# Will this change to a Trainium2 kernel pass its check?

The kernel runs 3 model parts in a row (gpt2xl, stablelm, starcoder3) on the 8 cores of one Trainium2 chip. It is written with Tile and Bass and kept as a source tree under src/, which a build step joins into one file. The check builds it, runs it in the instruction-level simulator with the race detector on, and compares the outputs with a reference. The source before the change passes.

## The change

~~~diff
--- a/src/gpt2xl/attention.py
+++ b/src/gpt2xl/attention.py
@@ -5,8 +5,7 @@
 from src.gpt2xl.config import DH, HEADS, HW
 BANK_KEYS = 512
 def head(core, h):
-    low, high = slice(0, DH), slice(DH, 2 * DH)
-    return ((core.sb("qk0")[low, :], core.sb("k0")[:]), (core.sb("qk0")[high, :], core.sb("k21")[high, :]), (core.sb("qk1")[low, :], core.sb("k21")[low, :]))[h]
+    return core.sb(f"q{h}"), core.sb("k01" if h < 2 else "k2")
 def scores(core, i, h, bank):
     nc, n = core.nc, (i + 1) * P
     q, k = head(core, h)
--- a/src/gpt2xl/head24.py
+++ b/src/gpt2xl/head24.py
@@ -2,7 +2,7 @@
 from src.common.cost import act, dve, product
 from src.common.softmax import weights
 from src.common.weave import On, Side, Take
-from src.gpt2xl.config import A, B, DH, KT, krows
+from src.gpt2xl.config import A, B, DH, KT
 BANK_KEYS = 512
 def project(core, c):
     nc, g, w, n = core.nc, core.vec["gh"], core.sb("w24"), c.own
@@ -14,8 +14,7 @@
     acc = core.ps(bank, [P, n])
     yield On("pe", KT * product(n))
     for k in range(KT):
-        r = krows(k)
-        nc.tensor.matmul(acc[:], lhsT=w[0:r, k, 0:P], rhs=own[0:r, k, :], start=k == 0, stop=k == KT - 1)
+        nc.tensor.matmul(acc[:], lhsT=w[:, k, 0:P], rhs=own[:, k, :], start=k == 0, stop=k == KT - 1)
     yield Side("dve", dve(n))
     nc.vector.tensor_scalar(qk[:], acc[:], g.col("qk24"), core.sb("qscale")[:, 1:2], ALU.add, ALU.mult)
     core.give(bank)
@@ -23,8 +22,7 @@
     acc = core.ps(bank, [n, DH])
     yield On("pe", KT * product(DH))
     for k in range(KT):
-        r = krows(k)
-        nc.tensor.matmul(acc[:], lhsT=own[0:r, k, :], rhs=w[0:r, k, P : P + DH], start=k == 0, stop=k == KT - 1)
+        nc.tensor.matmul(acc[:], lhsT=own[:, k, :], rhs=w[:, k, P : P + DH], start=k == 0, stop=k == KT - 1)
     yield On("dve", dve(DH))
     nc.vector.tensor_copy(out=v[:], in_=acc[:])
     core.give(bank)
@@ -60,7 +58,7 @@
     yield On("pe", len(blocks) * product(DH))
     for j, (x, r, _) in enumerate(blocks):
         nc.tensor.matmul(mix[:], lhsT=pt[0 : x.own, j, :], rhs=core.sb(f"v24_{x.name}")[:, r, :], start=j == 0, stop=j == len(blocks) - 1)
-    out, outT = core.sb(f"mix24_{c.name}", [n, DH]), core.sb(f"mix24T_{c.name}", [DH, n])
+    out, outT = core.sb(f"mix24_{c.name}", [n, DH]), core.sb(f"mix24T_{c.name}")
     yield On("dve", 150 + dve(DH))
     nc.vector.reciprocal(sm[:, 4:5], sm[:, 4:5])
     nc.vector.tensor_scalar(out[:], mix[:], sm[:, 4:5], None, ALU.mult)
@@ -70,6 +68,6 @@
     yield On("pe", product(P))
     nc.tensor.transpose(t[:], out[:], core.consts.ident[0:n, 0:n])
     yield On("dve", dve(n))
-    nc.vector.tensor_scalar(outT[:], t[:], g.col("v24", 0, DH), None, ALU.add)
+    nc.vector.tensor_scalar(outT[0:DH, :], t[:], g.col("v24", 0, DH), None, ALU.add)
     core.give(bank)
 
--- a/src/gpt2xl/loads.py
+++ b/src/gpt2xl/loads.py
@@ -23,7 +23,11 @@
     pool.memset(table[DH:P, 1::2], 1.0)
     pool.tensor_copy(out=core.sb("parity", [P, 1], F32)[:], in_=table[:, core.own("gpsimd", 1)])
 def clear(core):
-    core.nc.vector.memset(core.sb("wo", [P, KT, DP])[:, :, D:DP], 0.0)
+    wo = core.sb("wo", [P, KT, DP])
+    core.nc.vector.memset(wo[:, :, D:DP], 0.0)
+    core.nc.vector.memset(wo[DH:P, KT - 1, 0:D], 0.0)
+    for c in (A, B):
+        core.nc.vector.memset(core.sb(f"mix24T_{c.name}", [P, c.own])[DH:P, :], 0.0)
     for name in ("x_own", *(f"xn{i}" for i in range(4))):
         core.nc.gpsimd.memset(core.sb(name, [96 if name == "x_own" else P, DP])[:, D:DP], 0.0)
 def rows(core, tiles):
@@ -41,7 +45,7 @@
 def query_vectors(core):
     q, k = (given(core)[f"b_{n}"][core.own("scalar", HW)] for n in "qk")
     core.vec["gq"] = Vectors(core, "gq", [
-        ("qk0", 1, [(0, 0, q[0:P])]), ("qk1", 1, [(0, 0, q[P:HW]), (0, DH, k[0:DH])]), ("qk2", 1, [(0, 0, k[DH:HW])]),
+        ("qk0", 1, [(0, 0, q[0:P])]), ("qk1", 1, [(0, 0, k[0:P])]), ("qk2", 1, [(0, 0, q[P:HW]), (0, DH, k[P:HW])]),
     ], core.nc.scalar, core.nc.vector)
 def head_vectors(core):
     v = given(core)
@@ -56,12 +60,14 @@
     core.vec["g2"] = Vectors(core, "g2", [(n, FT if n == "b_up" else KT, split(v[n], P)) for n in ("g_m", "b_m", "b_up", "b_down")], core.nc.gpsimd)
 def queries_keys(core):
     nc, w = core.nc, core.sb("wqk", [P, KT, 2 * HW])
+    for t in (w, core.sb("wv", [P, KT, HW]), core.sb("w24", [P, KT, HW])):
+        nc.gpsimd.memset(t[LAST:P, KT - 1, :], 0.0)
     for i, n in enumerate("qk"):
         tiles_in(lambda out, in_: nc.sync.dma_start(out=out, in_=in_), w[:, :, i * HW : (i + 1) * HW], core.ins[f"{LAYER}w_{n}"][:, core.own("sync", HW)])
 def values(core):
-    tiles_in(lambda out, in_: core.nc.sync.dma_start(out=out, in_=in_), core.sb("wv", [P, KT, HW])[:], core.ins[LAYER + "w_v"][:, core.own("sync", HW)])
+    tiles_in(lambda out, in_: core.nc.sync.dma_start(out=out, in_=in_), core.sb("wv")[:], core.ins[LAYER + "w_v"][:, core.own("sync", HW)])
 def head24(core, n):
-    i, w24 = "qkv".index(n), core.sb("w24", [P, KT, HW])
+    i, w24 = "qkv".index(n), core.sb("w24")
     tiles_in(lambda out, in_: core.nc.sync.dma_start(out=out, in_=in_), w24[:, :, i * DH : (i + 1) * DH], core.ins[f"{LAYER}w_{n}"][:, HEADS * 8 * DH : D])
 def outputs(core):
     wo, src, quarter = core.sb("wo"), core.ins[LAYER + "w_o"], D // 4
@@ -75,9 +81,12 @@
     return core.stream.load(tile, [main, (tile[0:last, full, 0:cols], src[full * P : full * P + last, :])], urgent)
 def mlp(core):
     up = core.sb("wup", [P, KT, F])
+    core.nc.vector.memset(up[LAST:P, KT - 1, :], 0.0)
     return mlp_part(core, up, "w_up", KT - 1, F, LAST, True)
 def mlp_down(core):
     dn = core.sb("wdn", [P, FT, DP])
     core.nc.vector.memset(dn[:, :, D:DP], 0.0)
+    for rows in (slice(F % P, 2 * (F % P)), slice(2 * (F % P), P)):
+        core.nc.vector.memset(dn[rows, FT - 1, 0:D], 0.0)
     return mlp_part(core, dn, "w_down", FT - 1, D, F % P, False)
 
--- a/src/gpt2xl/mlp.py
+++ b/src/gpt2xl/mlp.py
@@ -3,7 +3,7 @@
 from src.common.gemm import gemm
 from src.common.norm import norm
 from src.common.weave import Either, Gap, On, Side, Wait
-from src.gpt2xl.config import A, B, EPS, FT, KT, LAST, frows, krows
+from src.gpt2xl.config import A, B, EPS, FLAST, FT, KT, LAST, frows
 from src.gpt2xl.qkv import tokens_of
 GELU_SET = "gelu_apprx_tanh_and_others"
 def norm2(core, c):
@@ -21,6 +21,9 @@
 def up(core, c, late):
     nc, g, h, w = core.nc, core.vec["g2"], tokens_of(core, "h2", c), core.sb("wup")
     hid = core.sb(f"hid_{c.name}", [P, FT, c.n])
+    yield On("dve", 400)
+    for rows in (slice(FLAST, 2 * FLAST), slice(2 * FLAST, P)):
+        nc.vector.memset(hid[rows, FT - 1, :], 0.0)
     def gelu(m, src):
         r = frows(m)
         core.use_table(GELU_SET)
@@ -33,7 +36,7 @@
             yield Side("act", act(c.n))
             gelu(m, ps)
         core.give(bank)
-    yield from gemm(core, c.banks, FT, KT, c.n, lambda m, k: w[0 : krows(k), k, m * P : m * P + frows(m)], lambda k: h[0 : krows(k), :, k, :], evacuate, frows)
+    yield from gemm(core, c.banks, FT, KT, c.n, lambda m, k: w[:, k, m * P : m * P + frows(m)], lambda k: h[:, :, k, :], evacuate, frows)
     if late:
         for i in B.tiles:
             yield Wait(f"soft{i}")
@@ -52,8 +55,8 @@
             core.copy(engine, to[:, :, m, :], ps.rearrange("p (s t) -> p s t", t=c.own))
             core.give(bank)
         def lhsT(m, k, first=first):
-            return w[0 : frows(k), k, (first + m) * P : (first + m + 1) * P]
-        yield from gemm(core, c.banks, last - first, FT, c.n, lhsT, lambda k: hid[0 : frows(k), k, :], evacuate)
+            return w[:, k, (first + m) * P : (first + m + 1) * P]
+        yield from gemm(core, c.banks, last - first, FT, c.n, lhsT, lambda k: hid[:, k, :], evacuate)
         core.weave.done[f"made{part}_{c.name}"] = core.weave.now
         yield Gap(dve(c.n))
         name = f"part{part}_{c.name}"
--- a/src/gpt2xl/oproj.py
+++ b/src/gpt2xl/oproj.py
@@ -1,13 +1,12 @@
 from src.common.core import ALU, BANK, F32, P
 from src.common.cost import dve, product
 from src.common.weave import On, Take
-from src.gpt2xl.config import DH, KT
+from src.gpt2xl.config import KT
 def passes(core, c):
     got = core.sb(f"got_{c.name}")[:].rearrange("p (r two) (j t) -> p r two j t", two=2, j=2)
     thirds = core.sb(f"thirds_{c.name}", [P, 4, c.own])
     core.nc.vector.tensor_tensor(thirds[:], got[:, :, 0, 1, :], got[:, :, 1, 1, :], ALU.add)
-    out = [(P, r, got[:, r // 2, r % 2, 0, :]) for r in range(8)] + [(P, 8 + r, thirds[:, r, :]) for r in range(4)]
-    return out + [(DH, 12, core.sb(f"mix24T_{c.name}")[:])]
+    return [*((r, got[:, r // 2, r % 2, 0, :]) for r in range(8)), *((8 + r, thirds[:, r, :]) for r in range(4)), (12, core.sb(f"mix24T_{c.name}")[:])]
 def project(core, c):
     nc, w, n = core.nc, core.sb("wo"), c.own
     x2, res = core.sb(f"x2_{c.name}", [P, KT, n], F32), core.sb("xres")
@@ -16,11 +15,11 @@
     for first in range(0, KT, each):
         bank = yield Take(c.banks)
         open_sums.append((range(first, min(KT, first + each)), bank, core.ps(bank, [P, each, n])))
-    for i, (rows, tile, mix) in enumerate(todo):
+    for i, (tile, mix) in enumerate(todo):
         for tiles, _, acc in open_sums:
             yield On("pe", len(tiles) * product(n))
             for m in tiles:
-                lhsT = w[0:rows, tile, m * P : (m + 1) * P]
+                lhsT = w[:, tile, m * P : (m + 1) * P]
                 nc.tensor.matmul(acc[:, m - tiles[0], :], lhsT=lhsT, rhs=mix, start=not i and m == tiles[0], stop=i == len(todo) - 1, skip_group_check=True)
     for tiles, bank, acc in open_sums:
         at = slice(tiles[0], tiles[-1] + 1)
--- a/src/gpt2xl/plan.py
+++ b/src/gpt2xl/plan.py
@@ -6,7 +6,7 @@
     "wo": (KT * DP * 2, "start", "o_b"), "wup": (KT * F * 2, "ld_mlp", "up_b"), "wdn": (FT * DP * 2, "ld_mlp", "down_b"),
     "x_own": (DP * 2, "start", "own"), "xres": (KT * 96 * 4, "own", "o_b"),
     "h1_a": (KT * A.n * 2, "ln1", "a_in"), "h1_b": (KT * B.n * 2, "ln1_b", "b_in"),
-    "qk0": (T * 2, "qkv_a", "attn_b"), "qk1": (T * 2, "qkv_a", "attn_b"), "qk2": (T * 2, "qkv_a", "attn_b"), "k0": (T * 2, "qkv_a", "attn_b"), "k21": (T * 2, "qkv_a", "attn_b"),
+    "q0": (T * 2, "start", "attn_b"), "q1": (T * 2, "start", "attn_b"), "q2": (T * 2, "start", "attn_b"), "k01": (T * 2, "qkv_a", "attn_b"), "k2": (T * 2, "qkv_a", "attn_b"),
     "v": (6 * HW * 2, "qkv_a", "attn_b"),
     "gap": ((7 * B.own + B.n) * 4, "start", "attn_a"), "parities": (32, "start", "attn_a"),
     "k24_a": (A.n * 2, "start", "mix24_b"), "v24_a": (8 * 64 * 2, "start", "mix24_b"), "k24_b": (B.n * 2, "start", "mix24_b"), "v24_b": (8 * 64 * 2, "start", "mix24_b"),
@@ -32,7 +32,7 @@
         f"h1own_{n}": (own, f"h24_{n}", f"h24_{n}"), f"qk24_{n}": (2 * c.own, f"h24_{n}", f"mix24_{n}"), f"v24o_{n}": (128, f"h24_{n}", f"mix24_{n}"),
         f"mask24_{n}": (2 * c.n, "start", f"mix24_{n}"), f"p24_{n}": (2 * (c.first + c.n), f"mix24_{n}", f"mix24_{n}"),
         f"pt24_{n}": (16 * c.own * 2, f"mix24_{n}", f"mix24_{n}"), f"sm24_{n}": (32, f"mix24_{n}", f"mix24_{n}"), f"mix24_{n}": (128, f"mix24_{n}", f"mix24_{n}"),
-        f"mix24T_{n}": (2 * c.own, f"mix24_{n}", f"o_{n}"), f"mixT_{n}": (2 * c.n * 2, f"attn_{n}", f"o_{n}"),
+        f"mix24T_{n}": (2 * c.own, "start", f"o_{n}"), f"mixT_{n}": (2 * c.n * 2, f"attn_{n}", f"o_{n}"),
         f"x2_{n}": (2 * own, f"o_{n}", f"down_{n}"), f"thirds_{n}": (4 * c.own * 2, f"o_{n}", f"o_{n}"), f"c_{n}": (2 * own, norm, norm), f"sq_{n}": (2 * own, norm, norm),
         f"st_{n}": (3 * c.own * 4, norm, norm), f"h2own_{n}": (own, norm, f"up_{n}"),
         f"hid_{n}": (FT * c.n * 2, f"up_{n}", f"down_{n}"), 
--- a/src/gpt2xl/qkv.py
+++ b/src/gpt2xl/qkv.py
@@ -1,46 +1,55 @@
 from src.common.core import ACT, ALU, F32, P
 from src.common.cost import act, copies, dve, product
-from src.common.gemm import gemm
+from src.common.gemm import BURST
 from src.common.weave import Either, On, Take
-from src.gpt2xl.config import DH, HW, KT, SCALE, T, krows
+from src.gpt2xl.config import DH, HW, KT, SCALE, T
 def tokens_of(core, name, c):
     return core.sb(f"{name}_{c.name}")[:].rearrange("p r (k t) -> p r k t", t=c.own)
+LOW, HIGH, ALL = slice(0, DH), slice(DH, P), slice(0, P)
 def first_scales(core):
     s = core.sb("qscale", [P, 6], F32)
-    core.nc.vector.memset(s[:, 0:2], SCALE)
-    core.nc.vector.memset(s[DH:P, 1:2], 1.0)
-    core.nc.vector.memset(s[:, 2:3], 1.0)
+    for rows, m, scale in ((ALL, 0, SCALE), (ALL, 1, 1.0), (LOW, 2, SCALE), (HIGH, 2, 1.0)):
+        core.nc.vector.memset(s[rows, m : m + 1], scale)
+    for h, zeros in enumerate((HIGH, LOW, HIGH)):
+        core.nc.vector.memset(core.sb(f"q{h}", [P, T])[zeros, :], 0.0)
 def scales(core):
     s = core.sb("qscale")
     yield On("dve", 200)
     core.nc.vector.tensor_tensor(s[:, 3:6], core.vec["gq"].cols[:, 0:3], s[:, 0:3], ALU.mult)
-def read(core, engine, m, out, ps):
+def read(core, engine, m, rows, out, ps):
     s = core.sb("qscale")
+    bias, scale = s[rows, 3 + m : 4 + m], s[rows, m : m + 1]
     if engine == "act":
-        core.nc.scalar.activation(out, ps, ACT.Identity, bias=s[:, 3 + m : 4 + m], scale=s[:, m : m + 1])
+        core.nc.scalar.activation(out, ps, ACT.Identity, bias=bias, scale=scale)
     else:
-        core.nc.vector.tensor_scalar(out, ps, s[:, m : m + 1], s[:, 3 + m : 4 + m], ALU.mult, ALU.add)
+        core.nc.vector.tensor_scalar(out, ps, scale, bias, ALU.mult, ALU.add)
 def queries_keys(core, c, tiles):
     nc, g, w, h, first, n = core.nc, core.vec["gq"], core.sb("wqk"), core.sb(f"h1_{c.name}"), tiles[0] * P, len(tiles) * P
-    dst = [core.sb(f"qk{m}", [P, T]) for m in range(3)]
-    at, own = slice(first, first + n), slice(first - c.first, first - c.first + n)
-    def evacuate(m, ps, bank):
+    k01, k2 = core.sb("k01", [P, T]), core.sb("k2", [P, T])
+    at, own, each = slice(first, first + n), slice(first - c.first, first - c.first + n), max(1, int(BURST / product(n)))
+    for m, parts in enumerate((((ALL, 0, P),), ((ALL, HW, P),), ((LOW, P, DH), (HIGH, HW + P, DH)))):
+        bank = yield Take(c.banks)
+        acc = core.ps(bank, [P, n])
+        for start in range(0, KT, each):
+            last = min(KT, start + each)
+            yield On("pe", (last - start) * product(n))
+            for k in range(start, last):
+                for rows, col, wide in parts:
+                    nc.tensor.matmul(acc[rows, :], lhsT=w[:, k, col : col + wide], rhs=h[:, k, own], start=k == 0, stop=k == KT - 1)
         if g.cols is None:
             yield from g.turn()
             yield from scales(core)
-        engine = yield Either({"dve": dve(n), "act": act(n) + 90}, side=m < 2)
-        read(core, engine, m, dst[m][:, at], ps)
+        for rows, out in (((LOW, core.sb("q0")), (HIGH, core.sb("q1"))), ((ALL, k01),), ((HIGH, k2), (LOW, core.sb("q2"))))[m]:
+            engine = yield Either({"dve": dve(n), "act": act(n) + 90}, side=m < 2)
+            read(core, engine, m, rows, out[rows, at], acc[rows, :])
         core.give(bank)
-    yield from gemm(core, c.banks, 3, KT, n, lambda m, k: w[0 : krows(k), k, m * P : (m + 1) * P], lambda k: h[0 : krows(k), k, own], evacuate)
-    k0, swapped = core.sb("k0", [DH, T]), core.sb("k21", [P, T])
-    for out, lhsT, rhs in ((k0, core.consts.ident[DH:P, DH:P], dst[1][DH:P, at]), (swapped, core.consts.swap[:], dst[2][:, at])):
-        bank = yield Take(c.banks)
-        ps = core.ps(bank, [P, n])[0 : out.shape[0], :]
-        yield On("pe", product(n))
-        nc.tensor.matmul(ps, lhsT=lhsT, rhs=rhs, start=True, stop=True)
-        engine = yield Either(copies(n, half=False))
-        core.copy(engine, out[:, at], ps)
-        core.give(bank)
+    bank = yield Take(c.banks)
+    ps = core.ps(bank, [P, n])[LOW, :]
+    yield On("pe", product(n) + 200)
+    nc.tensor.matmul(ps, lhsT=core.consts.ident[HIGH, HIGH], rhs=k2[HIGH, at], start=True, stop=True)
+    engine = yield Either(copies(n, half=False))
+    core.copy(engine, k2[LOW, at], ps)
+    core.give(bank)
 def values(core, c, tiles):
     nc, w, v, h = core.nc, core.sb("wv"), core.sb("v", [P, 6, HW]), core.sb(f"h1_{c.name}")
     for i in tiles:
@@ -48,8 +57,7 @@
         acc = core.ps(bank, [P, HW])
         yield On("pe", KT * product(HW))
         for k in range(KT):
-            r = krows(k)
-            nc.tensor.matmul(acc[:], lhsT=h[0:r, k, at : at + P], rhs=w[0:r, k, :], start=k == 0, stop=k == KT - 1)
+            nc.tensor.matmul(acc[:], lhsT=h[:, k, at : at + P], rhs=w[:, k, :], start=k == 0, stop=k == KT - 1)
         engine = yield Either(copies(HW, half=False))
         core.copy(engine, v[:, i, :], acc[:])
         core.give(bank)
--- a/src/stablelm/loads.py
+++ b/src/stablelm/loads.py
@@ -11,6 +11,7 @@
         yield from core.stream.load(w, [(w[:], core.ins[LAYER + key][:, :].rearrange("(k p) c -> p k c", p=P))])
 def down(core):
     w, src, full = core.sb("s_wd", [P, FT, D]), core.ins[LAYER + "w_down"], FT - 1
+    core.nc.gpsimd.memset(w[FLAST:P, full, :], 0.0)
     main = w[:, 0:full, :], src[0 : full * P, :].rearrange("(k p) c -> p k c", p=P)
     return core.stream.load(w, [main, (w[0:FLAST, full, :], src[full * P : F, :])])
 
--- a/src/stablelm/mlp.py
+++ b/src/stablelm/mlp.py
@@ -2,7 +2,7 @@
 from src.common.cost import act, dve, product
 from src.common.sections import Sections
 from src.common.weave import Gap, On, Side, Take
-from src.stablelm.config import FT, KT, OWN, OWNERS, PARTS, SUMS, TOKENS, frows
+from src.stablelm.config import FLAST, FT, KT, OWN, OWNERS, PARTS, SUMS, TOKENS, frows
 TANH_SETS = ("gelu_apprx_tanh_and_others", "exp_and_others")
 BLOCK = 4
 def gate_up(core):
@@ -10,6 +10,7 @@
     tmp = [core.sb(f"s_t{i}", [P, TOKENS], F32) for i in range(2)]
     if core.table not in TANH_SETS:
         core.use_table(TANH_SETS[0])
+    core.nc.gpsimd.memset(hid[FLAST:P, FT - 1, :], 0.0)
     sections = Sections(core, "gate_up", 4)
     for m in range(FT):
         banks = (yield Take("pairs")), (yield Take("pairs"))
@@ -68,7 +69,7 @@
         for i, acc in enumerate(banks):
             cols = slice((m + i) * P, (m + i + 1) * P)
             for k in range(FT):
-                mm = nc.tensor.matmul(acc[:], lhsT=w[0 : frows(k), k, cols], rhs=hid[0 : frows(k), k, :], start=k == 0, stop=k == FT - 1)
+                mm = nc.tensor.matmul(acc[:], lhsT=w[:, k, cols], rhs=hid[:, k, :], start=k == 0, stop=k == FT - 1)
             mm.then_inc(made, 1)
             engine, src = (nc.scalar if i % 2 else nc.vector), acc[:].rearrange("p (s t) -> p s t", t=OWN)
             engine.wait_ge(made, i + 1)
--- a/src/starcoder3/attention.py
+++ b/src/starcoder3/attention.py
@@ -40,13 +40,14 @@
     nc.vector.tensor_scalar(p, p, sm[:, 1:2], None, ALU.mult)
     yield from turn(core, p, pT)
     bank, v, vn = (yield Take("gemm")), core.sb("c_v"), core.sb("c_vn")
-    mix = core.ps(bank, [P, PAIRS, GROUP])
+    mix, rows = core.ps(bank, [P, PAIRS, GROUP]), [slice(i * GROUP, (i + 1) * GROUP) for i in range(PAIRS)]
     for i in range(PAIRS):
-        rows = slice(i * GROUP, (i + 1) * GROUP)
-        yield On("pe", (BLOCKS + 1) * product(GROUP))
+        yield On("pe", BLOCKS * product(GROUP))
         for b in range(BLOCKS):
-            nc.tensor.matmul(mix[:, i, :], lhsT=v[:, i, b * P : (b + 1) * P], rhs=pT[:, b, rows], start=b == 0, stop=False)
-        nc.tensor.matmul(mix[:, i, :], lhsT=vn[:, i, :], rhs=pT[0:1, BLOCKS, rows], start=False, stop=True)
+            nc.tensor.matmul(mix[:, i, :], lhsT=v[:, i, b * P : (b + 1) * P], rhs=pT[:, b, rows[i]], start=not i and not b, stop=False, skip_group_check=True)
+    yield On("pe", PAIRS * product(GROUP) + 200)
+    for i in range(PAIRS):
+        nc.tensor.matmul(mix[:, i, :], lhsT=vn[:, i, :], rhs=pT[0:1, BLOCKS, rows[i]], start=False, stop=i == PAIRS - 1, skip_group_check=True)
     out = core.sb("c_mix", [P, KV, GROUP, SEQS])
     yield On("dve", 400)
     for b in range(SEQS):
~~~

## Review

The change widens partition ranges to all 128 rows and adds zero fills: which source files exist, in order to find the norms that write h1 and h2, and the loads?

~~~text
$ wc -l src/*
    1 src/NAME
  206 src/build.py
   50 src/common/arena.py
   22 src/common/consts.py
   39 src/common/core.py
   14 src/common/cost.py
   45 src/common/exchange.py
   15 src/common/gemm.py
   45 src/common/norm.py
    7 src/common/sections.py
   20 src/common/softmax.py
   35 src/common/stream.py
   22 src/common/turn.py
   39 src/common/vectors.py
   19 src/common/warm.py
  123 src/common/weave.py
   85 src/gpt2xl/attention.py
   21 src/gpt2xl/config.py
   74 src/gpt2xl/head24.py
   82 src/gpt2xl/loads.py
   66 src/gpt2xl/mlp.py
   75 src/gpt2xl/norm1.py
   29 src/gpt2xl/oproj.py
   29 src/gpt2xl/output.py
   40 src/gpt2xl/plan.py
   56 src/gpt2xl/qkv.py
   32 src/links.py
   12 src/main.py
  185 src/schedule.py
    8 src/stablelm/config.py
   15 src/stablelm/loads.py
   77 src/stablelm/mlp.py
   34 src/stablelm/norm.py
   22 src/stablelm/output.py
   12 src/stablelm/plan.py
   55 src/starcoder3/attention.py
   11 src/starcoder3/config.py
   15 src/starcoder3/keys.py
   23 src/starcoder3/loads.py
   20 src/starcoder3/norm.py
   29 src/starcoder3/output.py
   15 src/starcoder3/plan.py
   62 src/starcoder3/qkv.py
 1886 total
~~~

The listing gave src/gpt2xl/norm1.py. The change now reads h1 over all 128 rows at k of KT-1. Does norm1 write rows 64 to 127 there?

~~~text
$ cat -n src/gpt2xl/norm1.py | sed -n '1,75p'
1	from src.common.core import ACT, ALU, BF16, F32, P
2	from src.common.cost import act, dve, dve_fast, product
3	from src.common.norm import rstd
4	from src.common.turn import turn_blocks
5	from src.common.weave import Either, Gap, On, Take, Wait
6	from src.gpt2xl.config import B, D, DP, EPS, KT, OWN
7	STATS = 400
8	def statistics_on_dve(core, x, st):
9	    nc, n = core.nc, D // STATS
10	    yield On("dve", n * 480 + 200)
11	    for j in range(n):
12	        nc.vector.bn_stats(out=st[:, j, :], in_=x[:, j * STATS : (j + 1) * STATS])
13	    mv = st[:, n, 0:2]
14	    nc.vector.bn_aggr(out=mv, in_=st[:, 0:n, :])
15	    yield On("act", 500)
16	    rstd(core, st[:, n, 2:3], mv[:, 1:2], 1.0, EPS)
17	    return mv[:, 0:1], st[:, n, 2:3]
18	def statistics_on_act(core, x, st, work):
19	    nc, total, less, square, scale = core.nc, *(st[:, 0, i : i + 1] for i in range(4))
20	    yield On("act", act(D) + 200)
21	    nc.scalar.activation(work, x, ACT.Identity, scale=1.0, accum_out=total)
22	    nc.scalar.mul(less, total, -1.0 / D)
23	    yield On("act", act(D) + 500)
24	    nc.scalar.activation(work, x, ACT.Square, bias=less, scale=1.0, accum_out=square)
25	    rstd(core, scale, square, 1.0 / D, EPS)
26	    return less, scale
27	def arrival(i):
28	    return (0.0, 0.0, 6500.0, 8000.0, 18500.0, 22000.0)[i]
29	def normalise(core, i, on_act, turn):
30	    nc, x = core.nc, core.sb(f"x{i}")[:, 0:D]
31	    st, xn = core.sb(f"ln1_st{turn}", [P, D // STATS + 1, 6], F32), core.sb(f"xn{turn}", [P, DP])
32	    yield Gap(max(0.0, arrival(i) - core.weave.now))
33	    mean, scale = yield from statistics_on_act(core, x, st, xn[:, 0:D]) if on_act else statistics_on_dve(core, x, st)
34	    yield On("dve", dve_fast(D))
35	    nc.vector.tensor_scalar(xn[:, 0:D], x, mean, scale, ALU.add if on_act else ALU.subtract, ALU.mult)
36	    core.weave.done[f"xn{i}"] = core.weave.now
37	def turn_pair(core, c, pair, turn):
38	    nc, g, h = core.nc, core.vec["g1"], core.sb(f"h1_{c.name}", [P, KT, c.n])
39	    at = slice((pair[0] - c.tiles[0]) * P, (pair[1] + 1 - c.tiles[0]) * P)
40	    yield from g.turn()
41	    for first in range(0, KT, 4):
42	        bank, tiles = (yield Take("four")), range(first, min(KT, first + 4))
43	        ps = core.ps(bank, [P, 4, 2 * P], BF16)
44	        yield On("pe", 2 * len(tiles) * product(P))
45	        for k in tiles:
46	            for j in range(2):
47	                nc.tensor.transpose(ps[:, k - first, j * P : (j + 1) * P], core.sb(f"xn{turn + j}")[:, k * P : (k + 1) * P], core.consts.ident[:])
48	        engine = yield Either({"act": len(tiles) * act(2 * P), "dve": len(tiles) * dve(2 * P)})
49	        for k in tiles:
50	            if engine == "act":
51	                nc.scalar.activation(h[:, k, at], ps[:, k - first, :], ACT.Identity, bias=g.col("b_a", k), scale=g.col("g_a", k))
52	            else:
53	                nc.vector.tensor_scalar(h[:, k, at], ps[:, k - first, :], g.col("g_a", k), g.col("b_a", k), ALU.mult, ALU.add)
54	        core.give(bank)
55	def norm1(core, c, on_act):
56	    w, under_way = core.weave, []
57	    for i in range(0, len(c.tiles), 2):
58	        pair, slot = (c.tiles[i], c.tiles[i + 1]), (yield Take("xn"))
59	        under_way.append((pair, slot, 2 * slot[0][1]))
60	        for j, t in enumerate(pair):
61	            w.spawn(f"norm{t}", w.within(w.current, normalise(core, t, t in on_act, 2 * slot[0][1] + j)), before="b" if c is B else "main")
62	    for pair, slot, turn in under_way:
63	        for t in pair:
64	            yield Wait(f"xn{t}")
65	        yield from turn_pair(core, c, pair, turn)
66	        core.give(slot)
67	        w.done[f"turned{pair[1]}"] = w.now
68	    yield Gap(400)
69	def residual(core):
70	    nc, g, x, res = core.nc, core.vec["gh"], core.sb("x_own"), core.sb("xres", [P, KT, OWN], F32)
71	    yield from g.turn()
72	    def evacuate(first, n, ps):
73	        yield On("dve", dve(n * OWN))
74	        nc.vector.tensor_tensor(res[:, first : first + n, :], ps, g.wide("b_o", n, first, OWN), ALU.add)
75	    yield from turn_blocks(core, "turn", KT, lambda k: x[:, k * P : (k + 1) * P], OWN, P, evacuate)
~~~

The diff showed a rewritten start flag pattern for mix with the flag on one product. Where do the docs explain the start flag, pending zero and accumulation groups, and whether the mark is per partition or per bank?

~~~text
$ grep -rnE 'pending|zero region|zero_region|start=|skip_group_check|accumulation group' docs
(library or docs, not printed)
~~~

The diff showed clear writing zeros into wo, and mlp_part passing whole tiles to the stream. How does the stream order its transfers after zero fills?

~~~text
$ cat -n src/common/stream.py | sed -n '1,35p'
1	from concourse import mybir
2	from src.common.weave import On
3	DEPTH, RINGS = 8, 2
4	ROW, PIECE = 512, 1 << 19
5	BYTES_PER_NS = 250
6	AFTER = mybir.DependencyInfo(mybir.DependencyClass.Sync, mybir.DependencyReason.DATA)
7	def pieces(out):
8	    rows, cols = 2 * out.shape[0], out.shape[-1]
9	    width = -(-cols // -(-cols // ROW))
10	    deep = max(1, PIECE // (rows * width)) if len(out.shape) == 3 else 1
11	    for k in range(0, out.shape[1] if len(out.shape) == 3 else 1, deep):
12	        for first in range(0, cols, width):
13	            at = slice(first, min(cols, first + width))
14	            yield (slice(None), slice(k, min(out.shape[1], k + deep)), at) if len(out.shape) == 3 else (slice(None), at)
15	class Stream:
16	    def __init__(self, core):
17	        self.core, self.sections = core, 0
18	        self.rings = [[core.tc.alloc_semaphore(f"stream{r}_{i}") for i in range(DEPTH)] for r in range(RINGS)]
19	    def load(self, tile, parts, urgent=False):
20	        core, sync, sent, done = self.core, self.core.nc.sync, {}, {}
21	        yield On("dma", 0.0)
22	        ring, self.sections = self.rings[self.sections % RINGS], self.sections + 1
23	        with core.tc.tile_critical(name=f"stream{self.sections}", done=done) as section:
24	            todo = [(out[at], in_[at]) for out, in_ in parts for at in pieces(out)]
25	            for turn, (out, in_) in enumerate(todo):
26	                i = turn % DEPTH
27	                if i in sent:
28	                    sync.wait_ge(ring[i], 16 * sent[i])
29	                sync.dma_start(out=out, in_=in_).then_inc(ring[i], 16)
30	                sent[i] = sent.get(i, 0) + 1
31	            done.update({(ring[i], 16 * n): [tile[:]] for i, n in sent.items()})
32	        if core.exchanged is not None and not urgent:
33	            core.tc.add_manual_dep(section, core.exchanged.ins.name, AFTER, reason="loads leave the DMA engines to the exchanges")
34	        for out, _ in todo:
35	            yield On("dma", out.nbytes() / BYTES_PER_NS)
~~~

The diff showed norm2 in src/gpt2xl/mlp.py, which imports the shared norm. Which rows does the shared norm write into its output?

~~~text
$ cat -n src/common/norm.py | sed -n '1,45p'
1	from src.common.core import ACT, ALU, AXIS, P
2	from src.common.cost import act, dve
3	from src.common.weave import On, Side, Take
4	ROOT_SET = "natural_log_exp_and_others"
5	def rstd(core, out, var, scale, eps):
6	    nc = core.nc
7	    rows = var.shape[0]
8	    core.use_table(ROOT_SET)
9	    nc.scalar.activation(out, var, ACT.Ln, bias=core.consts.eps(eps)[0:rows, :], scale=scale)
10	    nc.scalar.activation(out, out, ACT.Exp, scale=-0.5)
11	def sum_tiles(core, x, work):
12	    core.nc.vector.tensor_reduce(work, x.rearrange("p k t -> p t k"), AXIS.X, ALU.add)
13	def sum_partitions(core, bank, n, work):
14	    out = core.ps(bank, [P, n])
15	    core.nc.tensor.matmul(out[:], lhsT=core.consts.ones[:], rhs=work, start=True, stop=True)
16	    return out
17	def norm(core, x, c, sq, st, kt, last, n, eps, gain, bias, out, shape=lambda ap: ap):
18	    nc, width, once = core.nc, (kt - 1) * P + last, dve(kt * n)
19	    wide = lambda ap: ap.unsqueeze(1).to_broadcast([P, kt, n])
20	    yield On("dve", once)
21	    sum_tiles(core, x, st[:, 0, :])
22	    bank = yield Take("turn")
23	    yield On("pe", 500)
24	    total = sum_partitions(core, bank, n, st[:, 0, :])
25	    yield On("dve", once)
26	    nc.vector.scalar_tensor_tensor(c, wide(total[:]), -1.0 / width, x, ALU.mult, ALU.add)
27	    if last < P:
28	        nc.vector.memset(c[last:P, kt - 1, :], 0.0)
29	    core.give(bank)
30	    yield On("act", act(kt * n))
31	    nc.scalar.activation(sq, c, ACT.Square, scale=1.0)
32	    yield On("dve", once)
33	    sum_tiles(core, sq, st[:, 1, :])
34	    yield Side("dve", once)
35	    nc.vector.tensor_tensor(c, c, gain, ALU.mult)
36	    bank = yield Take("turn")
37	    yield On("pe", 500)
38	    total = sum_partitions(core, bank, n, st[:, 1, :])
39	    yield On("act", 2 * act(n))
40	    rstd(core, st[:, 2, :], total[:], 1.0 / width, eps)
41	    core.give(bank)
42	    yield On("dve", once)
43	    nc.vector.tensor_tensor(c, c, wide(st[:, 2, :]), ALU.mult)
44	    yield On("dve", once)
45	    nc.vector.tensor_tensor(out, shape(c), shape(bias), ALU.add)
~~~

The diff showed hid zeroed at the entry of the up stage and all rows read in up and down. Which rows of hid and h2 are written?

~~~text
$ cat -n src/gpt2xl/mlp.py | sed -n '1,66p'
1	from src.common.core import ACT, ALU, F32, P
2	from src.common.cost import act, copies, dve
3	from src.common.gemm import gemm
4	from src.common.norm import norm
5	from src.common.weave import Either, Gap, On, Side, Wait
6	from src.gpt2xl.config import A, B, EPS, FT, KT, LAST, frows, krows
7	from src.gpt2xl.qkv import tokens_of
8	GELU_SET = "gelu_apprx_tanh_and_others"
9	def norm2(core, c):
10	    nc, g, n = core.nc, core.vec["g2"], c.name
11	    yield from g.turn()
12	    x2 = core.sb(f"x2_{n}")
13	    work = [core.sb(f"{w}_{n}", [P, KT, c.own], F32)[:] for w in ("c", "sq")]
14	    st, own = core.sb(f"st_{n}", [P, 3, c.own], F32), core.sb(f"h2own_{n}", [P, KT, c.own])
15	    yield from norm(core, x2[:], *work, st, KT, LAST, c.own, EPS, g.wide("g_m", KT, 0, c.own), g.wide("b_m", KT, 0, c.own), own[:])
16	def send(core, c, alone):
17	    n, x2 = c.name, core.sb(f"x2_{c.name}")
18	    yield Side("dve", dve(KT * c.own))
19	    core.nc.vector.tensor_tensor(x2[:], x2[:], core.vec["g2"].wide("b_down", KT, 0, c.own), ALU.add)
20	    yield from core.link.gather(core.sb(f"h2_{n}")[:], core.sb(f"h2own_{n}")[:].rearrange("p k t -> p (k t)"), alone=alone, event=f"sent_h2_{n}")
21	def up(core, c, late):
22	    nc, g, h, w = core.nc, core.vec["g2"], tokens_of(core, "h2", c), core.sb("wup")
23	    hid = core.sb(f"hid_{c.name}", [P, FT, c.n])
24	    def gelu(m, src):
25	        r = frows(m)
26	        core.use_table(GELU_SET)
27	        nc.scalar.activation(hid[0:r, m, :], src, ACT.Gelu_apprx_tanh, bias=g.col("b_up", m, r), scale=1.0)
28	    def evacuate(m, ps, bank):
29	        if late:
30	            engine = yield Either(copies(c.n, half=False))
31	            core.copy(engine, hid[0 : frows(m), m, :], ps)
32	        else:
33	            yield Side("act", act(c.n))
34	            gelu(m, ps)
35	        core.give(bank)
36	    yield from gemm(core, c.banks, FT, KT, c.n, lambda m, k: w[0 : krows(k), k, m * P : m * P + frows(m)], lambda k: h[0 : krows(k), :, k, :], evacuate, frows)
37	    if late:
38	        for i in B.tiles:
39	            yield Wait(f"soft{i}")
40	        for m in range(FT):
41	            yield (On if m < 2 else Side)("act", act(c.n) + 1300 * (not m))
42	            gelu(m, hid[0 : frows(m), m, :])
43	    else:
44	        yield Gap(act(c.n))
45	def down(core, c, then):
46	    w, hid = core.sb("wdn"), core.sb(f"hid_{c.name}")
47	    for part, (first, last) in enumerate(c.parts):
48	        y = core.sb(f"part{part}_{c.name}", [P, 8, (last - first) * c.own])
49	        to = y[:].rearrange("p s (k t) -> p s k t", t=c.own)
50	        def evacuate(m, ps, bank):
51	            engine = yield Either(copies(c.n, half=False))
52	            core.copy(engine, to[:, :, m, :], ps.rearrange("p (s t) -> p s t", t=c.own))
53	            core.give(bank)
54	        def lhsT(m, k, first=first):
55	            return w[0 : frows(k), k, (first + m) * P : (first + m + 1) * P]
56	        yield from gemm(core, c.banks, last - first, FT, c.n, lhsT, lambda k: hid[0 : frows(k), k, :], evacuate)
57	        core.weave.done[f"made{part}_{c.name}"] = core.weave.now
58	        yield Gap(dve(c.n))
59	        name = f"part{part}_{c.name}"
60	        core.weave.spawn(name, core.weave.within(core.weave.current, finish_part(core, c, part, name, then)), before="main" if c is A else "b")
61	    for part in range(len(c.parts)):
62	        yield Wait(f"part{part}_{c.name}")
63	def finish_part(core, c, part, name, then):
64	    yield from core.link.scatter(core.sb(f"slots{part}_{c.name}")[:], core.sb(name)[:], event=f"sent_{name}")
65	    yield from then(part)
66	    core.weave.done[name] = core.weave.now
~~~

The diff showed head24 reading own over all rows. Which lines write own in src/gpt2xl/head24.py before that?

~~~text
$ cat -n src/gpt2xl/head24.py | sed -n '1,74p'
1	from src.common.core import ALU, BF16, F32, P
2	from src.common.cost import act, dve, product
3	from src.common.softmax import weights
4	from src.common.weave import On, Side, Take
5	from src.gpt2xl.config import A, B, DH, KT, krows
6	BANK_KEYS = 512
7	def project(core, c):
8	    nc, g, w, n = core.nc, core.vec["gh"], core.sb("w24"), c.own
9	    yield from g.turn()
10	    own = core.sb(f"h1own_{c.name}", [P, KT, n])
11	    yield On("act", act(KT * n))
12	    nc.scalar.copy(own[:], core.sb(f"h1_{c.name}")[:, :, core.own("scalar", n)])
13	    qk, v, bank = core.sb(f"qk24_{c.name}", [P, n]), core.sb(f"v24o_{c.name}", [n, DH]), (yield Take("turn"))
14	    acc = core.ps(bank, [P, n])
15	    yield On("pe", KT * product(n))
16	    for k in range(KT):
17	        r = krows(k)
18	        nc.tensor.matmul(acc[:], lhsT=w[0:r, k, 0:P], rhs=own[0:r, k, :], start=k == 0, stop=k == KT - 1)
19	    yield Side("dve", dve(n))
20	    nc.vector.tensor_scalar(qk[:], acc[:], g.col("qk24"), core.sb("qscale")[:, 1:2], ALU.add, ALU.mult)
21	    core.give(bank)
22	    bank = yield Take("turn")
23	    acc = core.ps(bank, [n, DH])
24	    yield On("pe", KT * product(DH))
25	    for k in range(KT):
26	        r = krows(k)
27	        nc.tensor.matmul(acc[:], lhsT=own[0:r, k, :], rhs=w[0:r, k, P : P + DH], start=k == 0, stop=k == KT - 1)
28	    yield On("dve", dve(DH))
29	    nc.vector.tensor_copy(out=v[:], in_=acc[:])
30	    core.give(bank)
31	    yield from core.link.gather(core.sb(f"k24_{c.name}")[:], qk[DH:P, :], more=True)
32	    yield from core.link.gather(core.sb(f"v24_{c.name}")[:], v[:])
33	def attend(core, c):
34	    nc, g, n, m = core.nc, core.vec["gh"], c.own, core.sb(f"mask24_{c.name}")
35	    chunks, q, keys = [x for x in (A, B) if x.first <= c.first], core.sb(f"qk24_{c.name}"), c.first + c.n
36	    bank = yield Take("score2")
37	    s = core.ps(bank, [n, 2 * BANK_KEYS])
38	    yield On("pe", 2 * product(keys))
39	    for x in chunks:
40	        at = slice(x.banks_at, x.banks_at + x.n)
41	        nc.tensor.matmul(s[:, at], lhsT=q[0:DH, :], rhs=core.sb(f"k24_{x.name}")[:].rearrange("p r t -> p (r t)"), start=True, stop=x is not c)
42	        if x is c:
43	            nc.tensor.matmul(s[:, at], lhsT=core.consts.ident[0:n, 0:n], rhs=m[:], start=False, stop=True)
44	    first = c.banks_at if c is A else B.banks_at
45	    p, pt, sm = core.sb(f"p24_{c.name}", [n, keys]), core.sb(f"pt24_{c.name}", [P, 16, n]), core.sb(f"sm24_{c.name}", [n, 8], F32)
46	    yield from weights(core, s[:, first : first + keys], keys, p[:], sm[:, 0:1], sm[:, 4:5])
47	    core.give(bank)
48	    blocks = [(x, r, x.banks_at - first + r * x.own) for x in chunks for r in range(8)]
49	    bank = yield Take("turn")
50	    t = core.ps(bank, [P, 16, n], BF16)
51	    yield On("pe", len(blocks) * product(n))
52	    for j, (x, r, col) in enumerate(blocks):
53	        nc.tensor.transpose(t[0 : x.own, j, :], p[:, col : col + x.own], core.consts.ident[0:n, 0:n])
54	    for i, x in enumerate(chunks):
55	        yield On("dve", dve(8 * n))
56	        nc.vector.tensor_copy(out=pt[0 : x.own, i * 8 : i * 8 + 8, :], in_=t[0 : x.own, i * 8 : i * 8 + 8, :])
57	    core.give(bank)
58	    bank = yield Take("turn")
59	    mix = core.ps(bank, [n, DH])
60	    yield On("pe", len(blocks) * product(DH))
61	    for j, (x, r, _) in enumerate(blocks):
62	        nc.tensor.matmul(mix[:], lhsT=pt[0 : x.own, j, :], rhs=core.sb(f"v24_{x.name}")[:, r, :], start=j == 0, stop=j == len(blocks) - 1)
63	    out, outT = core.sb(f"mix24_{c.name}", [n, DH]), core.sb(f"mix24T_{c.name}", [DH, n])
64	    yield On("dve", 150 + dve(DH))
65	    nc.vector.reciprocal(sm[:, 4:5], sm[:, 4:5])
66	    nc.vector.tensor_scalar(out[:], mix[:], sm[:, 4:5], None, ALU.mult)
67	    core.give(bank)
68	    bank = yield Take("turn")
69	    t = core.ps(bank, [DH, n], BF16)
70	    yield On("pe", product(P))
71	    nc.tensor.transpose(t[:], out[:], core.consts.ident[0:n, 0:n])
72	    yield On("dve", dve(n))
73	    nc.vector.tensor_scalar(outT[:], t[:], g.col("v24", 0, DH), None, ALU.add)
74	    core.give(bank)
~~~

The results showed norm writing full rows, h2own whole, and docs/trainium-docs/memories/02-psum.md lines 105 to 173 on clearing by bank and quadrant. stream.py opens a critical with done. Where do the docs define what such a section waits for?

~~~text
$ grep -rnE 'tile_critical|done=' docs
(library or docs, not printed)
~~~

head24.py line 20 reads column 1 of qscale, which the old first_scales filled with SCALE below row 64 and the diff fills with 1.0, so head 24 may lose its scale. The docs grep pointed to 02-tile.md lines 135 to 160: what does a section with done= wait for?

~~~text
$ cat -n docs/trainium-docs/programming-models/02-tile.md | sed -n '116,170p'
(library or docs, not printed)
~~~

What are SCALE, HW, DP and LAST in src/gpt2xl/config.py, so that the missing factor of head 24 can be stated?

~~~text
$ cat -n src/gpt2xl/config.py | sed -n '1,21p'
1	T, D, KT, LAST = 768, 1600, 13, 64
2	DP = KT * 128
3	HEADS, DH = 3, 64
4	HW = HEADS * DH
5	F, FT, FLAST = 800, 7, 32
6	EPS = 1e-05
7	SCALE = 0.125
8	OWN = 96
9	class Chunk:
10	    def __init__(self, name, first, n, parts):
11	        self.name, self.first, self.n, self.own = name, first, n, n // 8
12	        self.parts = parts
13	        self.banks = "gemm_b" if first else "gemm"
14	        self.tiles = range(first // 128, (first + n) // 128)
15	        self.at = 0 if first else 64
16	        self.banks_at = 0 if first else 512
17	A, B = Chunk("a", 0, 256, ((0, 8), (8, KT))), Chunk("b", 256, 512, ((0, 5), (5, 10), (10, KT)))
18	def frows(m):
19	    return FLAST if m == FT - 1 else 128
20	def krows(k):
21	    return LAST if k == KT - 1 else 128
~~~

head24.py line 20 multiplies the shared head by column 1 of qscale. Which lines of src name qscale or SCALE, and does another place scale the scores of that head?

~~~text
$ grep -rnE 'qscale|SCALE|DH \*\* |0\.125' src
src/starcoder3/config.py:11:SCALE = 0.088388348
src/starcoder3/qkv.py:5:from src.starcoder3.config import CACHE, GROUP, HEADS, KV, OWN, PAIRS, ROWS, SCALE, SEQS, TILES, TOKENS
src/starcoder3/qkv.py:46:        nc.vector.tensor_scalar(q[:, i, i * GROUP : (i + 1) * GROUP], rot[:, g * GROUP : (g + 1) * GROUP, b], SCALE, None, ALU.mult)
src/gpt2xl/config.py:7:SCALE = 0.125
src/gpt2xl/head24.py:20:    nc.vector.tensor_scalar(qk[:], acc[:], g.col("qk24"), core.sb("qscale")[:, 1:2], ALU.add, ALU.mult)
src/gpt2xl/plan.py:4:    "g2_rows": (256, "start", "o_a"), "g2": (4 * 46, "o_a", "down_b"), "qscale": (24, "start", "qkv_b"), "parity": (4, "start", "attn_b"),
src/gpt2xl/qkv.py:5:from src.gpt2xl.config import DH, HW, KT, SCALE, T, krows
src/gpt2xl/qkv.py:9:    s = core.sb("qscale", [P, 6], F32)
src/gpt2xl/qkv.py:10:    core.nc.vector.memset(s[:, 0:2], SCALE)
src/gpt2xl/qkv.py:14:    s = core.sb("qscale")
src/gpt2xl/qkv.py:18:    s = core.sb("qscale")
~~~

The diff puts a matmul in rows 64 to 127 of a bank whose rows 0 to 63 have an open group. Memories 02-psum.md lines 124 to 173 were pointed to by the earlier grep. Does the clearing by quadrant allow two groups in separate quadrants?

~~~text
$ cat -n docs/trainium-docs/memories/02-psum.md | sed -n '124,175p'
(library or docs, not printed)
~~~

The grep showed qscale read with column 1 in head24.py line 20, and src/gpt2xl/config.py line 7 giving 0.125. The docs make separate quadrants independent and say that, in a section with done=, Tile makes the body's instructions wait for what came earlier on the tensors they touch. Does the check report wrong values from the factor lost in head 24?

## Verdict

1. The change reads all 128 rows after zero fills, stores queries in zero-padded q0, q1, q2, and renumbers the qscale columns.
2. Heaviest risk: head24.py line 20 still multiplies by qscale column 1. Old first_scales (qkv.py lines 10 and 11) put SCALE = 0.125 (config.py line 7) in its rows 0 to 63 and 1.0 above. The new one puts 1.0 in all rows; the pair SCALE and 1.0 is now column 2. head24.py lines 39 to 46 apply no scale, and the grep for SCALE shows none for this head. Its scores are 1 / 0.125 = 8 times too large: finite but wrong.
3. Unwritten rows: norm1.py lines 49 to 53, norm.py line 45 and head24.py line 12 write all rows; zero fills cover the tails of weights and hid. Closed.
4. PSUM: halves of acc lie in separate quadrants, independent by 02-psum.md line 156. The single start of mix clears its bank's bits; later columns overwrite. Closed.
5. Fills beside sections: for a section with done=, 02-tile.md line 153 says that Tile holds each body instruction until earlier work on the tensors that it accesses is finished. Likely closed; library code was not read.
6. Open: whether the arena still fits with q0, q1, q2 and mix24T from start, and the size of the check's tolerance. Each weighs less than step 2.

Forecast: wrong values.

## The check

~~~text
tile_stack_gpt2xl_stablelm_starcoder3.py: 41 modules, 1741 lines
Relative error of output 0 in the simulator: 2.630e-01
Relative error of output 1 in the simulator: 2.317e-01
Relative error of output 2 in the simulator: 1.715e-01
E   AssertionError: relative error 2.629947e-01 > 2e-2 in output 0
E   assert 0.26299471811998376 < 0.02
1 failed
~~~

## Finding the cause

The check reports a relative error of 2.630e-01 in output 0 against a limit of 2e-2, so the values are wrong. The verdict named column 1 of qscale. Which lines of the changed source fill and read the columns of qscale?

~~~text
$ grep -rnE 'qscale|s\[rows|s\[:, |ALL, 0, SCALE' src/gpt2xl
src/gpt2xl/norm1.py:47:                nc.tensor.transpose(ps[:, k - first, j * P : (j + 1) * P], core.sb(f"xn{turn + j}")[:, k * P : (k + 1) * P], core.consts.ident[:])
src/gpt2xl/norm1.py:51:                nc.scalar.activation(h[:, k, at], ps[:, k - first, :], ACT.Identity, bias=g.col("b_a", k), scale=g.col("g_a", k))
src/gpt2xl/norm1.py:53:                nc.vector.tensor_scalar(h[:, k, at], ps[:, k - first, :], g.col("g_a", k), g.col("b_a", k), ALU.mult, ALU.add)
src/gpt2xl/norm1.py:74:        nc.vector.tensor_tensor(res[:, first : first + n, :], ps, g.wide("b_o", n, first, OWN), ALU.add)
src/gpt2xl/output.py:23:        nc.scalar.copy(rows[:, at * P : (at + count) * P], ps)
src/gpt2xl/output.py:25:    yield from core.link.gather(out[:, :], rows[:, 0 : cols.stop - cols.start], "R t d -> S (R t) d")
src/gpt2xl/head24.py:19:    nc.vector.tensor_scalar(qk[:], acc[:], g.col("qk24"), core.sb("qscale")[:, 1:2], ALU.add, ALU.mult)
src/gpt2xl/head24.py:39:        nc.tensor.matmul(s[:, at], lhsT=q[0:DH, :], rhs=core.sb(f"k24_{x.name}")[:].rearrange("p r t -> p (r t)"), start=True, stop=x is not c)
src/gpt2xl/head24.py:41:            nc.tensor.matmul(s[:, at], lhsT=core.consts.ident[0:n, 0:n], rhs=m[:], start=False, stop=True)
src/gpt2xl/head24.py:44:    yield from weights(core, s[:, first : first + keys], keys, p[:], sm[:, 0:1], sm[:, 4:5])
src/gpt2xl/plan.py:4:    "g2_rows": (256, "start", "o_a"), "g2": (4 * 46, "o_a", "down_b"), "qscale": (24, "start", "qkv_b"), "parity": (4, "start", "attn_b"),
src/gpt2xl/attention.py:16:        nc.tensor.matmul(s[:, first:last], lhsT=q[:, i * P : n], rhs=k[:, first:last], start=True, stop=not diagonal)
src/gpt2xl/attention.py:18:            nc.tensor.matmul(s[:, n - P : n], lhsT=core.consts.ident[:], rhs=core.consts.causal[:], start=False, stop=True)
src/gpt2xl/attention.py:19:    return s[:, 0:n]
src/gpt2xl/qkv.py:10:    s = core.sb("qscale", [P, 6], F32)
src/gpt2xl/qkv.py:11:    for rows, m, scale in ((ALL, 0, SCALE), (ALL, 1, 1.0), (LOW, 2, SCALE), (HIGH, 2, 1.0)):
src/gpt2xl/qkv.py:12:        core.nc.vector.memset(s[rows, m : m + 1], scale)
src/gpt2xl/qkv.py:16:    s = core.sb("qscale")
src/gpt2xl/qkv.py:18:    core.nc.vector.tensor_tensor(s[:, 3:6], core.vec["gq"].cols[:, 0:3], s[:, 0:3], ALU.mult)
src/gpt2xl/qkv.py:20:    s = core.sb("qscale")
src/gpt2xl/qkv.py:21:    bias, scale = s[rows, 3 + m : 4 + m], s[rows, m : m + 1]
src/gpt2xl/oproj.py:9:    return [*((r, got[:, r // 2, r % 2, 0, :]) for r in range(8)), *((8 + r, thirds[:, r, :]) for r in range(4)), (12, core.sb(f"mix24T_{c.name}")[:])]
src/gpt2xl/oproj.py:27:        nc.vector.tensor_tensor(x2[:, at, :], acc[:, 0 : len(tiles), :], res[:, at, c.at : c.at + n], ALU.add)
~~~

src/gpt2xl/qkv.py line 11 fills column 1 with 1.0 in all rows and column 2 with SCALE below row 64 and 1.0 above, while src/gpt2xl/head24.py line 19 reads column 1. Does reading column 2 bring the relative errors of the three outputs below the limit of 2e-2?

The check reports a relative error of 2.630e-01 in output 0, against a limit of 2e-2. In src/gpt2xl/head24.py line 19, the shared head adds its bias to queries (rows 0 to 63) and keys (rows 64 to 127) and multiplies by column 1 of qscale. Before the change that column held SCALE in rows 0 to 63 and 1.0 above. Lines 11 and 12 of src/gpt2xl/qkv.py, as changed, fill column 1 with 1.0 in all rows, since m = 1 now holds keys alone, and move the mixed pair to column 2. The queries of head 24 so lose the factor 0.125, and the scores that enter its softmax are 8 times too large. The change left the index at line 19 behind. Outputs 1 and 2 are wrong as well, likely because the later layers take the result of the first.

~~~diff
--- a/src/gpt2xl/head24.py
+++ b/src/gpt2xl/head24.py
@@ -16,7 +16,7 @@
     for k in range(KT):
         nc.tensor.matmul(acc[:], lhsT=w[:, k, 0:P], rhs=own[:, k, :], start=k == 0, stop=k == KT - 1)
     yield Side("dve", dve(n))
-    nc.vector.tensor_scalar(qk[:], acc[:], g.col("qk24"), core.sb("qscale")[:, 1:2], ALU.add, ALU.mult)
+    nc.vector.tensor_scalar(qk[:], acc[:], g.col("qk24"), core.sb("qscale")[:, 2:3], ALU.add, ALU.mult)
     core.give(bank)
     bank = yield Take("turn")
     acc = core.ps(bank, [n, DH])
~~~

The check will likely pass. Column 2 of qscale holds SCALE in rows 0 to 63 and 1.0 in rows 64 to 127, which are the values that column 1 held before the change, so the queries of head 24 regain their factor. All three relative errors should fall below 2e-2.

~~~text
tile_stack_gpt2xl_stablelm_starcoder3.py: 41 modules, 1741 lines
Relative error of output 0 in the simulator: 3.917e-03
Relative error of output 1 in the simulator: 5.489e-03
Relative error of output 2 in the simulator: 6.168e-03
1 passed
~~~

## Why

The changed src/gpt2xl/qkv.py fills column 1 of the tile qscale with 1.0 in all rows and puts the mixed pair, SCALE in rows 0 to 63 and 1.0 in rows 64 to 127, in column 2. In src/gpt2xl/head24.py, project still read column 1, so the shared head's queries lost the factor 0.125. That check failed with a relative error of 2.630e-01 in output 0. With only that read moved to column 2, the errors were 3.917e-03, 5.489e-03 and 6.168e-03, and the check passed. The kernel failed when head24.py read a qscale column with 1.0 in its query rows, and held, before the change and after the patch, when the column it read had SCALE there and 1.0 in the key rows.

Read before the verdict: src/gpt2xl/norm1.py:1-75, src/common/stream.py:1-35, src/common/norm.py:1-45, src/gpt2xl/mlp.py:1-66, src/gpt2xl/head24.py:1-74, docs/trainium-docs/programming-models/02-tile.md:116-170, src/gpt2xl/config.py:1-21, docs/trainium-docs/memories/02-psum.md:124-175.
